# Will this change to a Trainium2 kernel pass its check?

The kernel runs 3 model parts in a row (gpt2xl, stablelm, starcoder3) on the 8 cores of one Trainium2 chip. It is written with Tile and Bass and kept as a source tree under src/, which a build step joins into one file. The check builds it, runs it in the instruction-level simulator with the race detector on, and compares the outputs with a reference. The source before the change passes.

## The change

~~~diff
--- a/src/schedule.py
+++ b/src/schedule.py
@@ -86,8 +86,7 @@
     low, high = m.bank[0:4], m.bank[4:8]
     block(m, x, 5, high)
     with section(m, "ahead") as s:
-        ready = ahead2.hidden(m, s, m.bank[0:3])
-        project3.load(m, s, ready[0])
+        ready = ahead2.hidden(m, s, m.bank[0:3], lambda mark: project3.load(m, s, mark))
         first = ahead2.down(m, s, 0, (m.bank[3], m.bank[4]), ready)
         second = ahead2.down(m, s, 1, (m.bank[5], m.bank[6]), ready)
         first(s)
@@ -112,23 +111,18 @@
     project3.scatter(m, x)
     down2.scatter_a(m, x)
     block(m, x, 4, m.bank[0:4])
-    with section(m, "finish_b") as s:
+    with section(m, "backlog") as s:
         keys3.load(m, s, m.V3, "v_past")
         weights(m, s, [(m.wo3, "starcoder3_w_o")])
-        m.todo.fill(s, 5)
+        m.todo.fill(s, 10)
+        m.todo.flush(s)
+    down2.scatter_b(m, x, 0)
+    with section(m, "finish_b") as s:
+        m.todo.fill(s, 2)
         finish.run(m, s, (2, 3, 4, 5), m.bank[0:4], c1.CHUNKS)
-        m.todo.fill(s, 3)
-        m.todo.flush(s)
-    exchanges.gather_rest(m, x)
-    with section(m, "own3") as s:
-        m.todo.fill(s, 3)
-        enter3.own_columns(m, s)
-        m.stream.load(s, m.bo3w, [(m.bo3w, m.ins["starcoder3_b_o"][None, :].partition_broadcast(24))])
-    down2.scatter_b(m, x, 0)
-    with section(m, "down2") as s:
-        m.todo.fill(s)
         m.todo.flush(s)
     down2.scatter_b(m, x, 1)
+    exchanges.gather_rest(m, x)
 def starcoder3_attend(m, x):
     past, new = m.bank[1:3], m.bank[3]
     with section(m, "scores3") as s:
@@ -137,9 +131,9 @@
         turned = rotary3.key(m, s)
         views, marks = scores3.past_scores(m, s, rotary3.query(m, s, m.bank[0]), past)
         new_mark = scores3.new_scores(m, s, rotary3.key_columns(m, s, m.bank[4], turned), new)
-        m.sp.wait(new_mark)
+        enter3.own_columns(m, s)
+        m.stream.load(s, m.bo3w, [(m.bo3w, m.ins["starcoder3_b_o"][None, :].partition_broadcast(24))])
     exchanges.store_y0(m)
-    exchanges.store_rest(m)
     with section(m, "values3") as s:
         mark = scores3.minus_max(m, s, views, marks, new_mark, new, past, m.bank[0])
         warm.keep(m, s, m.bank[5], 3)
@@ -154,6 +148,7 @@
     down2.send(m, x)
     with section(m, "output3") as s:
         output3.run(m, s, m.bank[4])
+    exchanges.store_rest(m)
     output3.gather(m, x)
     down2.store(m)
     output3.store(m)
--- a/src/stablelm/ahead.py
+++ b/src/stablelm/ahead.py
@@ -3,17 +3,19 @@
 from src.stablelm import config as c
 ACT = mybir.ActivationFunctionType
 ALU = mybir.AluOpType
-def tiles(m, s, weights, bank, first=0):
+def tiles(m, s, weights, bank, first=0, after_first=None):
     for f, w in enumerate(weights, first):
         for k in range(c.KT):
             inst = m.nc.tensor.matmul(bank.f32[:, c.NA * f:c.NA * f + c.NA], w[:, k, :], m.h1T[:, 0:4, 16 * k:16 * k + 16],
                                       start=k == 0, stop=k == c.KT - 1)
+        if after_first and f == first:
+            after_first(m.pe.tick(inst))
     return m.pe.tick(inst)
-def hidden(m, s, banks):
+def hidden(m, s, banks, after_first):
     act, dve, cols = m.nc.scalar, m.nc.vector, [slice(128 * f, 128 * f + 128) for f in range(5)]
     gates, *ups = (bank.f32[:, 0:384].rearrange("p (f t) -> p f t", t=c.NA) for bank in banks)
     m.pe.wait(*banks[0].freed, *banks[1].freed, *banks[2].freed)
-    ready = tiles(m, s, [m.wg[:, :, a] for a in cols] + [m.wgu], banks[0])
+    ready = tiles(m, s, [m.wg[:, :, a] for a in cols] + [m.wgu], banks[0], after_first=after_first)
     m.act.wait(ready)
     act.activation(m.siluA[:, 0:5, :], gates[:, 0:5, :], ACT.Silu)
     a = m.act.tick(act.activation(m.siluA[0:64, 5, :], gates[0:64, 5, :], ACT.Silu))
--- a/src/stablelm/plan.py
+++ b/src/stablelm/plan.py
@@ -17,7 +17,7 @@
     m.recvA = p("recvA", "F", 12672, [64, c.D])
     m.hid2 = p("hid2", "G", 5376, [128, c.FT, c.NB])
     m.silu = [p(f"silu{i}", "G", 6912 + 512 * i, [128, c.NB], F32) for i in range(2)]
-    m.part2 = [p(f"part2{n}", "D", 2048 * n, [128, 1024]) for n in range(2)]
+    m.part2 = [p(f"part2{n}", "G", 2048 * n, [128, 1024]) for n in range(2)]
     m.recvB = p("recvB", "E", 8192, [128, c.D])
     m.y1 = p("y1own", "C", 0, [24, c.D])
     m.st2 = p("st2", "K", 1824, [96, 5, 6], F32)
~~~

## Review

The diff moves part2 in src/stablelm/plan.py from region "D" to region "G", offsets 2048 * n. This look starts from that hunk: which tiles are placed in "G" by this plan, and at what offsets?

~~~text
$ cat -n src/stablelm/plan.py | sed -n '1,60p'
1	from src.common.arena import F32
2	from src.stablelm import config as c
3	def place(m):
4	    p = m.arena.place
5	    m.wg = p("wg", "C", 0, [128, c.KT, 640])
6	    m.wu = p("wu", "C", 20480, [128, c.KT, 640])
7	    m.wgu = p("wgu", "C", 40960, [128, c.KT, 128])
8	    m.wd2 = p("wd2", "A", 0, [128, c.FT, c.D])
9	    m.sel = p("sel", "G", 14976, [96, c.NA + c.NB])
10	    m.xhatl = p("xhatl", "E", 8192, [96, c.D])
11	    m.gained = p("gained", "E", 12288, [128, 256], F32)
12	    m.h1own = [p(f"h1own{j}", "G", 13952 + 512 * j, [128, c.KT, 16]) for j in range(2)]
13	    m.h1T = p("h1T", "E", 0, [128, 16, 256])
14	    m.siluA = p("siluA", "G", 5376, [128, c.FT, c.NA], F32)
15	    m.hidA = p("hidA", "F", 11136, [128, c.FT, c.NA])
16	    m.partA = [p(f"partA{n}", "F", 2048 * n, [64, c.D // 2]) for n in range(2)]
17	    m.recvA = p("recvA", "F", 12672, [64, c.D])
18	    m.hid2 = p("hid2", "G", 5376, [128, c.FT, c.NB])
19	    m.silu = [p(f"silu{i}", "G", 6912 + 512 * i, [128, c.NB], F32) for i in range(2)]
20	    m.part2 = [p(f"part2{n}", "D", 2048 * n, [128, 1024]) for n in range(2)]
21	    m.recvB = p("recvB", "E", 8192, [128, c.D])
22	    m.y1 = p("y1own", "C", 0, [24, c.D])
23	    m.st2 = p("st2", "K", 1824, [96, 5, 6], F32)
24	    m.mv2 = p("mv2", "K", 2272, [96, 4], F32)
~~~

The page lists siluA and hid2 in "G" from 5376, silu from 6912, h1own from 13952 and sel from 14976; part2 would hold G bytes 0 to 4095 (two tiles at 2048 * n, 1024 columns each), clear of these if elements take two bytes. How a region's base is set was not shown. From the same hunk: which other tiles does the tree place in "G" or in "D"?

~~~text
$ grep -rnE '"[GD]",|"G"|"D"|def place|part2' src
src/starcoder3/plan.py:3:def place(m):
src/starcoder3/plan.py:11:    m.p16 = p("p16", "D", 12800, [128, c.DIN])
src/starcoder3/plan.py:12:    m.p8 = p("p8", "D", 16896, [128, c.DIN // 2])
src/starcoder3/plan.py:22:    m.x3 = p("x3", "D", 12800, [128, 512])
src/starcoder3/plan.py:23:    m.xhat3 = p("xhat3", "D", 13824, [128, 512])
src/starcoder3/plan.py:24:    m.gained3 = p("gained3", "D", 14848, [128, c.KT, 24], F32)
src/starcoder3/plan.py:25:    m.h3T = p("h3T", "D", 17152, [128, c.KT, 24])
src/starcoder3/plan.py:26:    m.spread = [p("spread0", "G", 13952, [128, 2, 128], F32), p("spread1", "D", 18944, [128, 2, 128], F32)]
src/starcoder3/plan.py:36:    m.turn = [p(f"turn{i}", "D", 13824 + 512 * i, [72, 128], F32) for i in range(2)]
src/starcoder3/plan.py:37:    m.turn += [p(f"turn{i}", "D", 12800 + i * 1024, [3, 256], F32) for i in (2, 3)]
src/starcoder3/plan.py:38:    m.qr = p("qr", "D", 16896, [72, 128])
src/starcoder3/plan.py:39:    m.kr = p("kr", "D", 17152, [3, 256])
src/starcoder3/plan.py:40:    m.vnb = p("vnb", "D", 17664, [3, 256])
src/starcoder3/plan.py:41:    m.kT3 = p("kT3", "D", 18176, [128, 2, 3])
src/starcoder3/plan.py:42:    m.qT3 = p("qT3", "D", 18208, [128, 72])
src/starcoder3/plan.py:43:    m.mx3 = [p(f"mx3{i}", "D", 18368 + 160 * i, [128, 72]) for i in range(3)]
src/starcoder3/plan.py:44:    m.P3 = p("P3", "G", 0, [128, c.NJ, c.NS])
src/starcoder3/plan.py:45:    m.pnew = p("pnew", "G", 1600, [3, 72])
src/starcoder3/plan.py:46:    m.mixT3 = p("mixT3", "G", 1760, [128, 72])
src/starcoder3/plan.py:47:    m.rs = p("rs", "G", 1920, [128, 72], F32)
src/starcoder3/plan.py:48:    m.snb = p("snb", "G", 2208, [3, 72])
src/starcoder3/plan.py:49:    m.diag = p("diag", "G", 2368, [72, 72])
src/starcoder3/plan.py:50:    m.neg72 = p("neg72", "G", 2528, [72, 1], F32)
src/common/arena.py:28:    def place(self, name, zone, at, shape, dtype=BF16):
src/common/tables.py:3:def place(m):
src/build.py:181:    def place(name):
src/gpt2xl/config.py:12:def place(b):
src/gpt2xl/plan.py:3:def place(m):
src/gpt2xl/plan.py:5:    m.hT = [p(f"hT{h}", "D", h * 9984, [128, c.KT, c.HALF]) for h in range(2)]
src/gpt2xl/plan.py:7:    m.h2T = [p(f"h2T{i}", "D", at, [128, 8, n, 48]) for i, (at, n) in enumerate(tiles)]
src/gpt2xl/plan.py:8:    m.recv = [p(f"recv{b}", "D", at, [128, c.D]) for b, at in enumerate((9984, 13184, 0, 3200, 6400, 9600))]
src/gpt2xl/plan.py:21:    m.QT = [p(f"QT{h}", "G", 2304 * h, [128, c.SLOTS, c.HALF]) for h in range(2)]
src/gpt2xl/plan.py:22:    m.KTr = [p(f"KTr{h}", "G", 4608 + 2304 * h, [128, c.SLOTS, c.HALF]) for h in range(2)]
src/gpt2xl/plan.py:23:    m.V = p("V", "G", 9216, [128, c.BLOCKS, c.SLOTS, 65])
src/gpt2xl/plan.py:24:    m.hid = [p(f"hid{h}", "G", 5376 * h, [128, 6, c.HALF]) for h in range(2)]
src/gpt2xl/plan.py:25:    m.hid6 = [p(f"hid6{h}", "G", 5376 * h + 4608, [128, c.HALF]) for h in range(2)]
src/gpt2xl/plan.py:26:    m.y0 = p("y0own", "G", 10752, [96, c.D])
src/gpt2xl/plan.py:33:    m.rowd = p("rowd", "G", 10752, [96, c.D])
src/stablelm/down.py:33:    return lambda s: flip.copied(m, s, (m.dve, m.act)[n % 2], m.part2[n // 2][:, a % 1024:a % 1024 + 512], ps, mark, bank)
src/stablelm/down.py:39:    x.scatter("R (S a) n -> S (R a) n", (m.recvB[:, 1024 * n:1024 * n + 1024], m.part2[n]))
(47 lines in all)
~~~

The grep shows more tenants of "G": gpt2xl QT, KTr, hid, hid6 (src/gpt2xl/plan.py:21-25) and starcoder3 P3, pnew, mixT3, rs, snb, diag, neg72 (bytes 0 on), so part2 may overlap hid0 and P3. This look follows that place call to its definition: how are zones laid out, and does the arena order tenants of the same bytes?

~~~text
$ cat -n src/common/arena.py | sed -n '1,60p'
1	from concourse import mybir
2	BF16, F32 = mybir.dt.bfloat16, mybir.dt.float32
3	P = 128
4	SLAB = 212_800
5	ZONE = dict(
6	    A=0,
7	    B=41_600,
8	    C=84_800,
9	    D=129_856,
10	    E=149_824,
11	    F=166_720,
12	    G=186_688,
13	    H=202_112,
14	    K=208_512,
15	)
16	class Bank:
17	    def __init__(self, nc, n):
18	        self.f32 = nc.alloc_psum_tensor(f"bank{n}", [P, 512], F32)[:]
19	        self.bf16 = self.f32.bitcast(BF16)
20	        self.freed = ()
21	class Arena:
22	    def __init__(self, nc):
23	        self.nc = nc
24	        self.base = (nc.sbuf_base + 31) // 32 * 32
25	        self.slab = nc.alloc_sbuf_tensor("slab", [P, SLAB], mybir.dt.uint8)
26	        self.bank = [Bank(nc, n) for n in range(8)]
27	        self.whole = {b.f32.tensor.name: b.f32 for b in self.bank}
28	    def place(self, name, zone, at, shape, dtype=BF16):
29	        size = 4 if dtype == F32 else 2
30	        for n in shape[1:]:
31	            size *= n
32	        start = ZONE[zone] + at
33	        assert start % 32 == 0 and start + size <= SLAB, (name, start, size)
34	        t = self.nc.alloc_sbuf_tensor_at(name, list(shape), dtype, offset=self.base + start)[:]
35	        self.whole[t.tensor.name] = t
36	        return t
~~~

The grep above names the gpt2xl tiles recv in "D" and hid, hid6, y0 in "G" at lines 8 and 24-33. Which of them share the old and the new bytes of part2, and with what shapes?

~~~text
$ cat -n src/gpt2xl/plan.py | sed -n '1,45p'
1	from src.common.arena import F32
2	from src.gpt2xl import config as c
3	def place(m):
4	    p = m.arena.place
5	    m.hT = [p(f"hT{h}", "D", h * 9984, [128, c.KT, c.HALF]) for h in range(2)]
6	    tiles = ((9984, c.CUT), (15360, c.KT - c.CUT), (0, c.KT))
7	    m.h2T = [p(f"h2T{i}", "D", at, [128, 8, n, 48]) for i, (at, n) in enumerate(tiles)]
8	    m.recv = [p(f"recv{b}", "D", at, [128, c.D]) for b, at in enumerate((9984, 13184, 0, 3200, 6400, 9600))]
9	    m.wqk = [p(f"wqk{i}", "E", 3328 * i, [128, c.KT, 128]) for i in range(3)]
10	    m.wv = p("wv", "E", 9984, [128, c.KT, 192])
11	    m.w24 = p("w24", "E", 14976, [128, c.KT, 192])
12	    m.xt = [p(f"xt{b}", "A", 3200 * b, [128, c.D]) for b in range(c.BLOCKS)]
13	    m.xhat = [p(f"centred{i}", "F", 3072 + 3200 * i, [128, c.D]) for i in range(3)]
14	    m.PT = [p(f"PT{i}", "F", 7680 + 4608 * i, [128, 6, c.HALF]) for i in range(2)]
15	    m.mix = [p(f"mix{h}", "F", 16896 + 1536 * h, [128, 3, 192]) for h in range(2)]
16	    m.mixown = p("mixown", "F", 0, [96, 8, 192])
17	    m.mixT = p("mixT", "F", 4096, [128, c.KT, 96])
18	    m.xhat2 = p("xhat2", "F", 7680, [96, c.D])
19	    m.h2own = p("h2own", "F", 10880, [128, 2, c.KT, 48])
20	    m.part = [p(f"part{i}", "F", 4736 + 3200 * i, [128, c.D]) for i in range(2)]
21	    m.QT = [p(f"QT{h}", "G", 2304 * h, [128, c.SLOTS, c.HALF]) for h in range(2)]
22	    m.KTr = [p(f"KTr{h}", "G", 4608 + 2304 * h, [128, c.SLOTS, c.HALF]) for h in range(2)]
23	    m.V = p("V", "G", 9216, [128, c.BLOCKS, c.SLOTS, 65])
24	    m.hid = [p(f"hid{h}", "G", 5376 * h, [128, 6, c.HALF]) for h in range(2)]
25	    m.hid6 = [p(f"hid6{h}", "G", 5376 * h + 4608, [128, c.HALF]) for h in range(2)]
26	    m.y0 = p("y0own", "G", 10752, [96, c.D])
27	    m.xres = p("xres", "H", 0, [96, c.D], F32)
28	    m.wo = p("wo", "A", 0, [128, c.KT, c.D])
29	    m.wup = p("wup", "B", 0, [128, c.KT, c.FF])
30	    m.wdn = p("wdn", "B", 21504, [128, 6, c.D])
31	    m.wdn6 = p("wdn6", "B", 40704, [128, 400])
32	    m.wup6 = p("wup6", "F", 13408, [128, c.KT, 128])
33	    m.rowd = p("rowd", "G", 10752, [96, c.D])
34	    m.stage1 = p("stage1", "H", 0, [26, 128])
35	    m.stage1b = p("stage1b", "H", 256, [3, 128])
36	    m.stage1c = p("stage1c", "H", 512, [33, 128])
37	    m.st = [p(f"st{i}", "K", at, [128, 4, 6], F32) for i, at in enumerate((2304, 2112))]
38	    m.mv = [p(f"mv{i}", "K", at, [128, 4], F32) for i, at in enumerate((2400, 2208))]
39	    m.mx = [p(f"mx{i}", "K", at, [128, 3, 2], F32) for i, at in enumerate((1760, 1824))]
40	    m.negm = p("negm", "K", 2432, [128, c.SLOTS, c.BLOCKS])
41	    m.rinv = [p(f"rinv{i}", "K", at, [128, 3], F32) for i, at in enumerate((2496, 2240))]
42	    m.bv = p("bv", "K", 2528, [128, 192])
43	    last_head(m, p)
44	def last_head(m, p):
45	    m.xown = p("xown", "C", 0, [96, c.D])
~~~

The first grep shows src/stablelm/down.py:33 as a writer of part2 and line 39 as its use in a scatter. What waits stand before the write, and which steps do the functions scatter_b, scatter_a and send hold?

~~~text
$ cat -n src/stablelm/down.py | sed -n '1,80p'
1	from functools import partial
2	import ml_dtypes
3	import numpy as np
4	from concourse import bass, mybir
5	from src.common import flip, gemm
6	from src.common.consts import rows_of
7	from src.stablelm import config as c
8	ALU = mybir.AluOpType
9	OWN = slice(64, 96)
10	def load_selectors(m, s):
11	    table = np.zeros((8, 32, c.NA + c.NB), np.float32)
12	    for r in range(8):
13	        for a in range(16):
14	            table[r, a, 16 * r + a if r < 4 else 64 + 16 * r + a] = 1
15	            if r < 4:
16	                table[r, 16 + a, 64 + 16 * r + a] = 1
17	    t = m.nc.inline_tensor(table.astype(ml_dtypes.bfloat16), "t_selectors")
18	    m.stream.load(s, m.sel, [(m.sel[OWN, :], t[bass.ds(m.pid, 1)].rearrange("r p n -> (r p) n"))])
19	def residual(m, s, ready):
20	    m.pool.wait(ready)
21	    m.pool.tick(m.nc.gpsimd.tensor_copy(m.wd2[OWN, 5, 0:c.DIN], m.y0[OWN, :]))
22	    m.pool.tick(m.nc.gpsimd.tensor_copy(m.wd2[OWN, 5, c.DIN:c.D], m.y0[OWN, 0:c.D - c.DIN]))
23	    s.last(m.pool, m.wd2, m.y0)
24	def select(m, s, hid, cols):
25	    mark = m.pool.tick(m.nc.gpsimd.tensor_copy(hid[OWN, 5, :], m.sel[OWN, cols]))
26	    s.last(m.pool, hid, m.sel)
27	    return mark
28	def chunk(m, n, bank, s):
29	    m.todo.flush(s)
30	    a, ps = 512 * n, bank.f32[:, 0:512]
31	    pairs = [(m.hid2[0:c.drows(f), f, :], m.wd2[0:c.drows(f), f, a:a + 512]) for f in range(c.FT)]
32	    mark = gemm.chain(m, s, ps, bank, pairs, later={4: m.silu_free[0], 5: m.silu_free[1]})
33	    return lambda s: flip.copied(m, s, (m.dve, m.act)[n % 2], m.part2[n // 2][:, a % 1024:a % 1024 + 512], ps, mark, bank)
34	def units(m, banks):
35	    return [partial(chunk, m, n, banks[n % len(banks)]) for n in range(4)]
36	def scatter_a(m, x):
37	    x.scatter("R (S a) n -> S (R a) n", *((m.recvA[:, 1024 * n:1024 * n + 1024], m.partA[n]) for n in range(2)))
38	def scatter_b(m, x, n):
39	    x.scatter("R (S a) n -> S (R a) n", (m.recvB[:, 1024 * n:1024 * n + 1024], m.part2[n]))
40	def finish(m, s, bank):
41	    m.pe.wait(*bank.freed)
42	    for k, (lhsT, src) in enumerate(((m.pick8[0:64, 16:48], m.recvA), (rows_of(m, 8, 32), m.recvB))):
43	        for g in range(4):
44	            inst = m.nc.tensor.matmul(bank.f32[32 * g:32 * g + 32, :], lhsT, src[:, 512 * g:512 * g + 512], start=not k, stop=k == 1,
45	                                      tile_position=(0, 32 * g))
46	    mark = m.pe.tick(inst)
47	    s.last(m.pe, m.pick, m.pick8, m.recvA, m.recvB, bank.f32)
48	    marks = [flip.copied(m, s, (m.dve, m.act)[g % 2], m.y1[:, 512 * g:512 * g + 512], bank.f32[32 * g:32 * g + 24, :], mark, bank)
49	             for g in range(4)]
50	    bank.freed = tuple(marks)
51	def send(m, x):
52	    x.gather("R a n -> S (R a) n", (m.y1a, m.y1[0:8, :]), (m.y1b, m.y1[8:24, :]))
53	def store(m):
54	    for to, src in ((0, m.y1a), (64, m.y1b[64:128, :]), (128, m.y1b[0:64, :])):
55	        m.nc.sync.dma_start(m.outs[1][to:to + 64, :], src, cond=m.pid == 0, max_dma_last_dim=2048)
~~~

The diff hunks edit src/schedule.py from line 86 to 159. What is the order of sections, exchanges and queue fills around them up to line 129, and where do the writers of the gpt2xl hid tiles and the todo additions stand?

~~~text
$ cat -n src/schedule.py | sed -n '50,129p'
50	        hidden2.gate_weights(m, s)
51	        pads.repeated(m, s)
52	        mark = project.multiply(m, s, mixT, m.bank[2:6])
53	        norm2.run(m, s, mark, m.bank[6:8] + m.bank[0:2])
54	    exchanges.gather_h2(m, x)
55	    with section(m, "keys") as s:
56	        norm2.with_bias(m, s)
57	        keys3.turn(m, s, m.bank[2:6])
58	def gpt2xl_up(m):
59	    def loads_of_the_next(mark):
60	        weights(m, s, [(m.wd2, "stablelm_w_down")], mark)
61	        hidden2.up_weights(m, s)
62	        down2.load_selectors(m, s)
63	    with section(m, "up1") as s:
64	        up.run(m, s, 1, m.bank[0:4], ((0, 1, 2, 3), (4, 5, 6)), loads_of_the_next)
65	def block(m, x, b, banks, before=None):
66	    with section(m, f"down{b}") as s:
67	        if before:
68	            before(s)
69	        down.run(m, s, b, banks)
70	    exchanges.scatter_part(m, x, b)
71	def gpt2xl_down(m, x):
72	    low, high = m.bank[0:4], m.bank[4:8]
73	    block(m, x, 0, high)
74	    block(m, x, 1, low)
75	    with section(m, "up0") as s:
76	        up.run(m, s, 0, high, [(f,) for f in range(4)])
77	        mark = finish.run(m, s, (0, 1), low, c2.STATS, enter2.statistics(m, s))
78	        centred = enter2.centre(m, s, mark)
79	        down2.residual(m, s, centred[0])
80	        down2.select(m, s, m.hidA, slice(0, 64))
81	        up.run(m, s, 0, high, [(f,) for f in range(4, 7)])
82	        enter2.turn(m, s, centred, low[0])
83	    enter2.gather(m, x)
84	    exchanges.send_y0(m, x)
85	def ahead(m, x):
86	    low, high = m.bank[0:4], m.bank[4:8]
87	    block(m, x, 5, high)
88	    with section(m, "ahead") as s:
89	        ready = ahead2.hidden(m, s, m.bank[0:3])
90	        project3.load(m, s, ready[0])
91	        first = ahead2.down(m, s, 0, (m.bank[3], m.bank[4]), ready)
92	        second = ahead2.down(m, s, 1, (m.bank[5], m.bank[6]), ready)
93	        first(s)
94	    enter3.gather_parts(m, x, 0)
95	    with section(m, "ahead_b") as s:
96	        second(s)
97	    enter3.gather_parts(m, x, 1)
98	    block(m, x, 2, low, lambda s: (enter3.selectors(m, s), down2.select(m, s, m.hid2, slice(64, 192))))
99	    block(m, x, 3, high)
100	    m.todo.add(hidden2.units(m, m.bank[5:8]) + down2.units(m, (m.bank[7], m.bank[5], m.bank[6])))
101	def starcoder3_enter(m, x):
102	    with section(m, "rows3") as s:
103	        mark = enter3.sums(m, s, m.bank[4])
104	        m.todo.fill(s)
105	        mark = enter3.spread(m, s, mark, m.bank[0])
106	        m.todo.fill(s)
107	        mark = enter3.centre(m, s, mark, m.bank[0])
108	        h3 = enter3.turn(m, s, mark, m.bank[1])
109	        m.todo.fill(s)
110	        project3.run(m, s, h3, m.bank[2])
111	        m.todo.flush(s)
112	    project3.scatter(m, x)
113	    down2.scatter_a(m, x)
114	    block(m, x, 4, m.bank[0:4])
115	    with section(m, "finish_b") as s:
116	        keys3.load(m, s, m.V3, "v_past")
117	        weights(m, s, [(m.wo3, "starcoder3_w_o")])
118	        m.todo.fill(s, 5)
119	        finish.run(m, s, (2, 3, 4, 5), m.bank[0:4], c1.CHUNKS)
120	        m.todo.fill(s, 3)
121	        m.todo.flush(s)
122	    exchanges.gather_rest(m, x)
123	    with section(m, "own3") as s:
124	        m.todo.fill(s, 3)
125	        enter3.own_columns(m, s)
126	        m.stream.load(s, m.bo3w, [(m.bo3w, m.ins["starcoder3_b_o"][None, :].partition_broadcast(24))])
127	    down2.scatter_b(m, x, 0)
128	    with section(m, "down2") as s:
129	        m.todo.fill(s)
~~~

SLAB zones are fixed byte offsets without ordering: C=84800, D=129856, E=149824, G=186688. Old part2 bytes lie under recv2 and recv3 (D 0 and 3200), new ones under hid0 and P3. Hazards: part2 over hid0; P3, snb, diag over part2 during scatter_b; recvB; project3.load after one wg tile; the lost sp wait. From the diff's project3.load and P3: where do starcoder3 tiles lie?

~~~text
$ cat -n src/starcoder3/plan.py | sed -n '1,60p'
1	from src.common.arena import BF16, F32
2	from src.starcoder3 import config as c
3	def place(m):
4	    p = m.arena.place
5	    m.KT3 = p("KT3", "A", 24576, [128, c.PAIRS, c.NJ, 128])
6	    m.Kn = p("Kn", "E", 0, [128, c.PAIRS, c.NJ, 128])
7	    m.V3 = p("V3", "B", 3584, [128, c.PAIRS, c.NJ, 128])
8	    m.w3 = p("w3", "B", 0, [128, c.KT, 448])
9	    m.w3s = p("w3s", "E", 13312, [128, 2, c.KT, 32])
10	    m.b3w = p("b3w", "E", 13312, [24, 448])
11	    m.p16 = p("p16", "D", 12800, [128, c.DIN])
12	    m.p8 = p("p8", "D", 16896, [128, c.DIN // 2])
13	    m.wo3 = p("wo3", "B", 21504, [128, c.KT, 384])
14	    m.gb3 = p("gb3", "K", 1408, [128, 12, 4])
15	    m.stage3 = p("stage3", "H", 1024, [12, 512])
16	    m.pick8 = p("pick8", "K", 3808, [128, 48])
17	    enter(m, p)
18	    attention(m, p)
19	def enter(m, p):
20	    m.x3w = m.nc.dram_tensor("x3w", [c.T, c.D], BF16)[:, :]
21	    m.arena.whole[m.x3w.tensor.name] = m.x3w
22	    m.x3 = p("x3", "D", 12800, [128, 512])
23	    m.xhat3 = p("xhat3", "D", 13824, [128, 512])
24	    m.gained3 = p("gained3", "D", 14848, [128, c.KT, 24], F32)
25	    m.h3T = p("h3T", "D", 17152, [128, c.KT, 24])
26	    m.spread = [p("spread0", "G", 13952, [128, 2, 128], F32), p("spread1", "D", 18944, [128, 2, 128], F32)]
27	    m.st3 = p("st3", "K", 1952, [128, 6], F32)
28	    m.mv3 = p("mv3", "K", 2272, [128, 4], F32)
29	    m.q3 = p("q3", "B", 0, [24, 448], F32)
30	    m.q3low = p("q3low", "B", 1792, [24, 448], F32)
31	def attention(m, p):
32	    m.q72 = p("q72", "F", 16768, [72, 128], F32)
33	    m.kn = p("kn", "F", 17280, [3, 256], F32)
34	    m.vn = p("vn", "F", 18304, [3, 256], F32)
35	    m.mixall = p("mixall", "B", 41504, [128, 8, 72])
36	    m.turn = [p(f"turn{i}", "D", 13824 + 512 * i, [72, 128], F32) for i in range(2)]
37	    m.turn += [p(f"turn{i}", "D", 12800 + i * 1024, [3, 256], F32) for i in (2, 3)]
38	    m.qr = p("qr", "D", 16896, [72, 128])
39	    m.kr = p("kr", "D", 17152, [3, 256])
40	    m.vnb = p("vnb", "D", 17664, [3, 256])
41	    m.kT3 = p("kT3", "D", 18176, [128, 2, 3])
42	    m.qT3 = p("qT3", "D", 18208, [128, 72])
43	    m.mx3 = [p(f"mx3{i}", "D", 18368 + 160 * i, [128, 72]) for i in range(3)]
44	    m.P3 = p("P3", "G", 0, [128, c.NJ, c.NS])
45	    m.pnew = p("pnew", "G", 1600, [3, 72])
46	    m.mixT3 = p("mixT3", "G", 1760, [128, 72])
47	    m.rs = p("rs", "G", 1920, [128, 72], F32)
48	    m.snb = p("snb", "G", 2208, [3, 72])
49	    m.diag = p("diag", "G", 2368, [72, 72])
50	    m.neg72 = p("neg72", "G", 2528, [72, 1], F32)
51	    m.y3low = p("y3low", "H", 3712, [24, 384], F32)
52	    m.y3 = p("y3", "C", 4096, [24, 384])
53	    m.x3own = p("x3own", "C", 4864, [24, 384])
54	    m.bo3w = p("bo3w", "C", 5632, [24, 384])
55	    m.mixc = p("mixc", "C", 6400, [128, 24, 24])
56	    m.cosb = p("cosb", "K", 3040, [72, 64])
57	    m.sinb = p("sinb", "K", 3168, [72, 64])
58	    m.ss = p("ss", "K", 3296, [72, 2, 64], F32)
59	    m.mask3 = p("mask3", "K", 3904, [3, 2, 3, 12])
~~~

The prior results leave open how a section, s.last, a scatter, a gather and the todo list wait. From the names in src/schedule.py and src/stablelm/down.py: where are these, project3.load, chain, copied, units and the exchanges defined?

~~~text
$ grep -rnE 'def (section|last|scatter|gather|fill|flush|add|load|chain|copied|units|run|scatter_part|store_rest|store_y0|gather_rest|own_columns|new_scores|minus_max|send_y0|gather_h2)\(' src
src/starcoder3/output.py:3:def run(m, s, bank):
src/starcoder3/output.py:13:def gather(m, x):
src/starcoder3/values.py:5:def run(m, s, marks, total, mix):
src/starcoder3/values.py:25:def gather(m, x):
src/starcoder3/project.py:3:def load(m, s, *after):
src/starcoder3/project.py:18:def run(m, s, ready, bank):
src/starcoder3/project.py:22:def scatter(m, x):
src/starcoder3/enter.py:51:def own_columns(m, s):
src/starcoder3/scores.py:21:def new_scores(m, s, ready, new):
src/starcoder3/scores.py:31:def minus_max(m, s, views, marks, new_mark, new, past, turn):
src/starcoder3/keys.py:3:def load(m, s, dst, name, *after):
src/schedule.py:166:def run(m):
src/common/flip.py:37:def copied(m, s, line, dst, ps, mark, bank, *free):
src/common/backlog.py:5:    def add(self, units):
src/common/backlog.py:7:    def fill(self, s, n=1):
src/common/backlog.py:12:    def flush(self, s):
src/common/gemm.py:2:def chain(m, s, out, bank, pairs, *ready, later=None):
src/common/lines.py:23:    def last(self, line, *tensors):
src/common/lines.py:27:    def fill(self, done):
src/common/lines.py:35:def section(m, name):
src/common/stream.py:8:    def load(self, s, dst, parts, *after, reads=(), by=None):
src/common/exchange.py:10:    def gather(self, pattern, *sends, **sizes):
src/common/exchange.py:12:    def scatter(self, pattern, *sends, **sizes):
src/build.py:158:def load(name):
src/gpt2xl/down.py:3:def run(m, s, b, banks):
src/gpt2xl/norm2.py:7:def run(m, s, stats_mark, banks):
src/gpt2xl/front.py:11:def run(m):
src/gpt2xl/exchanges.py:7:def gather_h2(m, x):
src/gpt2xl/exchanges.py:10:def scatter_part(m, x, b):
src/gpt2xl/exchanges.py:12:def send_y0(m, x):
src/gpt2xl/exchanges.py:14:def store_y0(m):
src/gpt2xl/exchanges.py:18:def gather_rest(m, x):
src/gpt2xl/exchanges.py:20:def store_rest(m):
src/gpt2xl/head24.py:31:def gather(m, x):
src/gpt2xl/up.py:16:def run(m, s, half, banks, groups, after_first=None):
src/gpt2xl/finish.py:6:def run(m, s, blocks, banks, chunks, after=None):
src/stablelm/down.py:34:def units(m, banks):
src/stablelm/enter.py:37:def gather(m, x):
src/stablelm/hidden.py:14:def units(m, banks):
src/stablelm/hidden.py:17:def chain(m, f, up, bank, s):
~~~

The page puts w3 at B 0 (over wup), w3s at E 13312, P3 at G 0, snb at G 2208 over part2's bytes. Definitions lie in src/common/lines.py:23-35 and src/starcoder3/project.py:3 among others. From the grep of s.last and section: what does a section set at its start and end?

~~~text
$ cat -n src/common/lines.py | sed -n '1,80p'
1	from contextlib import contextmanager
2	class Line:
3	    def __init__(self, m, name, engine, step=1):
4	        self.name, self.e, self.sem, self.step = name, engine, m.tc.alloc_semaphore("line_" + name), step
5	        self.n, self.seen, self.part = 0, {}, None
6	    def tick(self, inst):
7	        inst.then_inc(self.sem, self.step)
8	        self.n += self.step
9	        return self, self.n, self.part
10	    def wait(self, *marks):
11	        for mark in marks:
12	            if mark is None or mark[2] != self.part or self.seen.get(mark[0].name, 0) >= mark[1]:
13	                continue
14	            self.seen[mark[0].name] = mark[1]
15	            self.e.wait_ge(mark[0].sem, mark[1])
16	    def mark(self):
17	        return self, self.n, self.part
18	    def settle(self):
19	        self.wait(self.mark())
20	class Section:
21	    def __init__(self, m, serial):
22	        self.m, self.ends, self.serial = m, {}, serial
23	    def last(self, line, *tensors):
24	        for t in tensors:
25	            name = t.tensor.name
26	            self.ends.setdefault(name, [self.m.arena.whole[name], {}])[1][line.name] = (line, line.n)
27	    def fill(self, done):
28	        for t, by in self.ends.values():
29	            for line, n in by.values():
30	                done.setdefault((line.sem, n), []).append(t)
31	        for line in self.m.lines:
32	            if line.n:
33	                done.setdefault((line.sem, line.n), [])
34	@contextmanager
35	def section(m, name):
36	    done, s = {}, Section(m, m.sections)
37	    m.sections += 1
38	    for line in m.lines:
39	        line.n, line.seen, line.part = 0, {}, s.serial
40	    with m.tc.tile_critical(name=name, done=done):
41	        yield s
42	        s.fill(done)
43	def make(m):
44	    nc = m.nc
45	    m.sections = 0
46	    m.pe, m.act, m.dve, m.pool, m.sp = (
47	        Line(m, n, e) for n, e in (("pe", nc.tensor), ("act", nc.scalar), ("dve", nc.vector), ("pool", nc.gpsimd), ("sp", nc.sync)))
48	    m.lines = [m.pe, m.act, m.dve, m.pool, m.sp]
~~~

A section resets each line's count and marks; Line.wait skips a mark from another section (line 12), and tile_critical gets ends per tensor. hid0, P3 over part2 cross sections; Tile's byte rule was not shown. From project3.load, own_columns and the removed m.sp.wait: what do they wait on, read and write?

~~~text
$ grep -rnE 'm\.sp|stream\.load|x3own|x3w|w3s|w3\[|m\.mixc|new_mark|snb|diag|neg72|P3\[|rest|y0b|rowd' src/starcoder3
src/starcoder3/output.py:7:        marks.append(m.dve.tick(v.tensor_copy(m.mixc[:, 12 * g:12 * g + 12, :].rearrange("p x (c t) -> p x c t", c=8), src)))
src/starcoder3/output.py:8:    s.last(m.dve, m.mixall, m.mixc)
src/starcoder3/output.py:10:    pairs = [(one, m.x3own), (one, m.bo3w)] + [(m.mixc[:, h, :], m.wo3[:, h, :]) for h in range(24)]
src/starcoder3/values.py:9:    pairs = [(m.ones, m.P3[:, j, :]) for j in range(c.NJ)] + [(m.ones[0:3, :], m.pnew)]
src/starcoder3/values.py:17:            nc.tensor.matmul(out[:, cols], m.V3[:, a, j, :], m.P3[:, j, cols], start=j == 0, stop=False)
src/starcoder3/project.py:5:    ready = m.stream.load(s, m.w3s, [(m.w3s[:, i].rearrange("p (g j) n -> p g (j n)", j=4), w) for i, w in enumerate(short)], *after)
src/starcoder3/project.py:7:    m.stream.load(s, m.w3, [(m.w3[:, 4 * g:4 * g + 4, 0:384], w_q[:, g]) for g in range(6)])
src/starcoder3/project.py:11:    m.stream.load(s, m.b3w, parts, copied)
src/starcoder3/project.py:15:        mark = m.pool.tick(m.nc.gpsimd.tensor_copy(m.w3[:, :, 384 + 32 * i:416 + 32 * i], m.w3s[:, i]))
src/starcoder3/project.py:16:    s.last(m.pool, m.w3, m.w3s)
src/starcoder3/project.py:19:    pairs = [(m.ident[0:24, 0:24], m.b3w)] + [(m.h3T[:, k, :], m.w3[:, k, :]) for k in range(c.KT)]
src/starcoder3/plan.py:9:    m.w3s = p("w3s", "E", 13312, [128, 2, c.KT, 32])
src/starcoder3/plan.py:20:    m.x3w = m.nc.dram_tensor("x3w", [c.T, c.D], BF16)[:, :]
src/starcoder3/plan.py:21:    m.arena.whole[m.x3w.tensor.name] = m.x3w
src/starcoder3/plan.py:26:    m.spread = [p("spread0", "G", 13952, [128, 2, 128], F32), p("spread1", "D", 18944, [128, 2, 128], F32)]
src/starcoder3/plan.py:48:    m.snb = p("snb", "G", 2208, [3, 72])
src/starcoder3/plan.py:49:    m.diag = p("diag", "G", 2368, [72, 72])
src/starcoder3/plan.py:50:    m.neg72 = p("neg72", "G", 2528, [72, 1], F32)
src/starcoder3/plan.py:53:    m.x3own = p("x3own", "C", 4864, [24, 384])
src/starcoder3/plan.py:55:    m.mixc = p("mixc", "C", 6400, [128, 24, 24])
src/starcoder3/enter.py:10:    for n, to in enumerate(m.spread):
src/starcoder3/enter.py:13:    s.last(m.dve, *m.spread, m.ident)
src/starcoder3/enter.py:40:        inst, at = m.nc.tensor.matmul(out, m.spread[g // 2][:, g % 2, :], src, start=not g, stop=False, skip_group_check=True), at + 6 * n
src/starcoder3/enter.py:42:    s.last(m.pe, *m.spread, m.st3, bank.f32)
src/starcoder3/enter.py:52:    whole = m.stream.load(s, m.x3w, [(m.x3w[:, 512 * g:512 * g + 512], m.x3[c.tokens(g % 4), :]) for g in range(6)], reads=(m.x3,))
src/starcoder3/enter.py:53:    m.stream.load(s, m.x3own, [(m.x3own, m.x3w[:, bass.ds(m.pid * 384, 384)])], whole, reads=(m.x3w,))
src/starcoder3/scores.py:31:def minus_max(m, s, views, marks, new_mark, new, past, turn):
src/starcoder3/scores.py:33:    m.act.wait(new_mark)
src/starcoder3/scores.py:34:    snb = m.act.tick(nc.scalar.copy(m.snb, new.f32[0:3, 0:72]))
src/starcoder3/scores.py:35:    s.last(m.act, m.snb, new.f32)
src/starcoder3/scores.py:41:    m.pe.wait(snb, mark, *turn.freed)
src/starcoder3/scores.py:43:    m.dve.wait(m.pe.tick(nc.tensor.transpose(turn.bf16[0:72, 128:131], m.snb, m.ident[0:3, 0:3])))
src/starcoder3/scores.py:44:    mark = m.dve.tick(v.tensor_reduce(m.neg72, turn.bf16[0:72, 0:131], AX.X, ALU.max, negate=True))
src/starcoder3/scores.py:47:    mark = m.dve.tick(v.tensor_scalar(m.diag, m.ident[0:72, 0:72], m.neg72, None, ALU.mult))
src/starcoder3/scores.py:48:    s.last(m.pe, m.mx3[2], m.snb, m.ident, turn.f32)
src/starcoder3/scores.py:49:    s.last(m.dve, m.neg72, m.diag, m.ident, turn.f32, *m.mx3, *(b.f32 for b in past))
src/starcoder3/scores.py:55:        m.act.wait(m.pe.tick(nc.tensor.matmul(views[i], m.ones[0:72, :], m.diag.unsqueeze(1).to_broadcast([72, n, 72]),
src/starcoder3/scores.py:57:        out.append(m.act.tick(nc.scalar.activation(m.P3[:, 7 * i:7 * i + n, :], views[i], ACT.Exp, scale=c.SCALE)))
src/starcoder3/scores.py:60:    m.act.wait(m.pe.tick(nc.tensor.matmul(ps, m.ones[0:72, 0:3], m.diag, start=False, stop=True, skip_group_check=True)))
src/starcoder3/scores.py:63:    s.last(m.pe, m.ones, m.diag, new.f32, *(b.f32 for b in past))
(41 lines in all)
~~~

From the diff's finish_b section, which now runs m.todo.fill(s, 2) ahead of finish.run over recv tiles 2 to 5: what does finish.run in gpt2xl wait for and read, and can a unit filled before it share its bytes?

~~~text
$ cat -n src/gpt2xl/finish.py | sed -n '1,60p'
1	from concourse import mybir
2	from src.common import gemm
3	from src.common.consts import rows_of
4	from src.gpt2xl import config as c
5	ALU = mybir.AluOpType
6	def run(m, s, blocks, banks, chunks, after=None):
7	    lo, n = 16 * c.place(blocks[0]), 16 * len(blocks)
8	    for i in range(0, len(chunks), 2):
9	        pair, use = chunks[i:i + 2], [banks[(i + g) % len(banks)] for g in range(2)]
10	        chains = [[(rows_of(m, 16 * j, n), m.recv[b][:, a:a + size]) for j, b in enumerate(blocks)] for a, size in pair]
11	        outs, read = gemm.beside(m, s, n, 512, use, chains)
12	        for g, (a, size) in enumerate(pair):
13	            m.dve.wait(read)
14	            out, x = m.y0[lo:lo + n, a:a + size], m.xres[lo:lo + n, a:a + size]
15	            mark = m.dve.tick(m.nc.vector.tensor_tensor(out, x, outs[g][:, 0:size], ALU.add))
16	            use[g].freed = (mark,)
17	            s.last(m.dve, use[g].f32, m.xres, m.y0)
18	            if after:
19	                mark = after(i + g, a, size, mark)
20	    return mark
~~~

The grep of definitions pointed to src/stablelm/hidden.py:14 and src/stablelm/down.py:34 for the units that m.todo holds, and the diff changes how many run per section. How many hidden units are there, which banks and tiles do they use, and which marks do they leave for down.py's chunk?

~~~text
$ cat -n src/stablelm/hidden.py | sed -n '1,60p'
1	from functools import partial
2	from concourse import mybir
3	from src.common import gemm
4	from src.common.stream import tiled
5	from src.stablelm import config as c
6	ACT = mybir.ActivationFunctionType
7	ALU = mybir.AluOpType
8	def gate_weights(m, s):
9	    m.stream.load(s, m.wg, tiled(m.wg, m.ins["stablelm_w_gate"][:, 0:640]))
10	def up_weights(m, s):
11	    g, u = m.ins["stablelm_w_gate"], m.ins["stablelm_w_up"]
12	    m.stream.load(s, m.wu, tiled(m.wu, u[:, 0:640]))
13	    m.stream.load(s, m.wgu, tiled(m.wgu[:, :, 0:64], g[:, 640:704]) + tiled(m.wgu[:, :, 64:128], u[:, 640:704]))
14	def units(m, banks):
15	    chains = [(f, up) for f in range(c.FT) for up in (False, True)][:2 * c.FT - 1]
16	    return [partial(chain, m, f, up, banks[n % len(banks)]) for n, (f, up) in enumerate(chains)]
17	def chain(m, f, up, bank, s):
18	    w, cols = (m.wgu, slice(0, 128)) if f == 5 else (m.wu if up else m.wg, slice(128 * f, 128 * f + 128))
19	    ps, tmp, r = bank.f32[:, 0:c.NB], m.silu[f % 2], c.frows(f)
20	    mark = gemm.chain(m, s, ps, bank, [(w[:, k, cols], m.h1T[:, 4:12, 16 * k:16 * k + 16]) for k in range(c.KT)])
21	    def follow(s):
22	        if not up:
23	            m.act.wait(mark, *m.silu_free[f % 2])
24	            m.silu_ready[f % 2] = m.act.tick(m.nc.scalar.activation(tmp[0:r, :], ps[0:r, :], ACT.Silu))
25	            bank.freed = (m.silu_ready[f % 2],)
26	            s.last(m.act, bank.f32, tmp)
27	        if up or f == 5:
28	            m.dve.wait(mark, m.silu_ready[f % 2])
29	            for here, there in ((slice(0, 64), slice(64, 128)), (slice(64, 128), slice(0, 64))):
30	                inst = m.nc.vector.tensor_tensor(m.hid2[0:r, f, there], tmp[0:r, here], ps[128 - r:128, here], ALU.mult)
31	            d = m.dve.tick(inst)
32	            bank.freed, m.silu_free[f % 2] = (d,), (d,)
33	            s.last(m.dve, bank.f32, tmp, m.hid2)
34	    return follow
~~~

The lines show finish.run reads recv and writes y0 (G 10752), and hidden.py builds 11 chains if c.FT is 6, as down.py's f up to 5 suggests. Bodies of exchanges, stream, backlog and project3.load's unprinted lines were not read. The question for the check: does the kernel pass with part2 in G and the later store_rest?

## Verdict

1. The change moves part2 from D to G 0-4095, runs chunks before finish.run, starts project3.load after one gate tile, and moves own_columns, gather_rest and store_rest.
2. In D, part2 lay over recv2 and recv3, which finish.run reads; its units ran after it. In G it is clear of recv and of y0 at 10752, hid2 at 5376 and silu at 6912, so chunks 2 and 3 may precede finish.run.
3. G 0-4095 also holds hid0, P3, snb and diag. Their accesses stand in other sections than part2's writes; ordering across sections is likely Tile's work by bytes, which was not read.
4. Units: 11 chains and 4 chunks. Fill takes likely 3, 10 and 2, so scatter_b(0) follows chunks 0 and 1. Chain 10 shares bank 6 with chain 7 and waits for its vector mark, which covers hid2 up to f=3; silu_free covers f=4 and f=5 (down.py:32).
5. project3.load fills w3 at B 0 (over wup) and w3s at E 13312; h1T ends at E 8192 and the gate weights lie in C. up0 is ahead on the tensor engine, so the first tile's mark likely suffices.
6. own_columns reads x3 at D 12800-13823, which the turn tiles, from 13824, leave alone.
7. Open: the bytes that gather_rest fills until the later store_rest, and the lost sp wait, likely a matter of time. The part2 risk weighs most and comes out safe.

Forecast: passes.

## The check

~~~text
tile_stack_gpt2xl_stablelm_starcoder3.py: 46 modules, 1818 lines
Relative error of output 0 in the simulator: 3.959e-03
Relative error of output 1 in the simulator: 5.808e-03
Relative error of output 2 in the simulator: 6.412e-03
1 passed
~~~

## What the pass rests on

The check passed with relative errors of 3.959e-03, 5.808e-03 and 6.412e-03, so the kernel passes with part2 in G and the later store_rest. That does not show why. The question now: does the safety rest on part2's zone, once chunks precede finish.run, so that the old zone D makes the check fail?

Zone G keeps part2 apart from the received blocks. In D, part2 tile 0 covers bytes 0 to 2047 of recv2 (0 to 3199), and part2 tile 1, at 2048 to 4095, covers the rest of recv2 and the start of recv3 (3200 to 6399). The changed schedule likely writes chunks 0 and 1 in section backlog, while finish.run still has to read both received tiles. It should read bytes last written through part2.

~~~diff
--- a/src/stablelm/plan.py
+++ b/src/stablelm/plan.py
@@ -17,7 +17,7 @@
     m.recvA = p("recvA", "F", 12672, [64, c.D])
     m.hid2 = p("hid2", "G", 5376, [128, c.FT, c.NB])
     m.silu = [p(f"silu{i}", "G", 6912 + 512 * i, [128, c.NB], F32) for i in range(2)]
-    m.part2 = [p(f"part2{n}", "G", 2048 * n, [128, 1024]) for n in range(2)]
+    m.part2 = [p(f"part2{n}", "D", 2048 * n, [128, 1024]) for n in range(2)]
     m.recvB = p("recvB", "E", 8192, [128, c.D])
     m.y1 = p("y1own", "C", 0, [24, c.D])
     m.st2 = p("st2", "K", 1824, [96, 5, 6], F32)
~~~

The bad read should be that of recv2 by finish.run's matmul in section finish_b, and the check should report bytes potentially conflicting with part20, likely written by the chunks in section backlog.

~~~text
tile_stack_gpt2xl_stablelm_starcoder3.py: 46 modules, 1818 lines
E   concourse.bass_interp.WorkerFailure: Worker process crashed during simulation: 1 (exit code 1), 3 (exit code 1), 4 (exit code 1), 5 (exit code 1), 6 (exit code 1), 7 (exit code 1), 8 (exit code 1)
E   Worker 1 raised RuntimeError: Attempt to read data for sbuf tensor timed_kernel/recv2_112 (id: 25) accessed memory that's potentially conflicting with
E     - timed_kernel/part20_210 (debug: Some(OpDebugInfo(OpDebugInfoData { op_name: None, tensorizer_id: None, filename: Some("tile_stack_gpt2xl_stablelm_starcoder3.py"), lineno: Some(37), bass_funcname: Some("common_arena__Arena.place"), kernel_name: Some("test_tile_stack_gpt2xl_stablelm_starcoder3:timed_kernel"), 
E    [len(self.mem_ids) = 182]
E   caused by RuntimeError: in instruction I-3395: OpDebugInfo(OpDebugInfoData { op_name: None, tensorizer_id: None, filename: Some("tile_stack_gpt2xl_stablelm_starcoder3.py"), lineno: Some(443), bass_funcname: Some("common_gemm__beside"), kernel_name: Some("test_tile_stack_gpt2xl_stablelm_starcoder3:timed_kernel"), 
E   (The other workers' errors are in this exception's `raised`, and on stderr.)
1 failed
~~~

## Why

In src/stablelm/plan.py the change places part2 in zone G at bytes 0 to 4095, apart from recv2 and recv3, which src/gpt2xl/plan.py keeps in zone D from 0 and 3200. Section backlog, with its fill of 10, now stands before finish.run, which reads both. With only the zone set back to D, worker 1 raised an error in common_gemm__beside: a read of recv2 met bytes potentially conflicting with part20. The runs do not isolate what orders part2 against hid0 and P3 in G, nor the moved store_rest, the removed sp wait or the earlier project3.load. In this kernel, part2 in D failed when units that write it were filled before finish.run, and held in the source before the change, where they came after it; part2 in G held with them filled before it.

Read before the verdict: src/stablelm/plan.py:1-60, src/common/arena.py:1-60, src/gpt2xl/plan.py:1-45, src/stablelm/down.py:1-80, src/schedule.py:50-129, src/starcoder3/plan.py:1-60, src/common/lines.py:1-80, src/gpt2xl/finish.py:1-60, src/stablelm/hidden.py:1-60.
